# Will this change to a Trainium2 kernel pass its check?

The kernel runs 3 model parts in a row (unet, mamba780, pythia1b) on the 8 cores of one Trainium2 chip. It is written with Tile and Bass and kept as a source tree under src/, which a build step joins into one file. The check builds it, runs it in the instruction-level simulator with the race detector on, and compares the outputs with a reference. The source before the change passes.

## The change

~~~diff
--- a/src/schedule.py
+++ b/src/schedule.py
@@ -25,11 +25,13 @@
     conv.block1(k)
     load.late_dmas(k)
     after_gather(k, 0, k.act)
+    stream.issue_by(k.act, k.sem("w.c"), unet.taps(k, 2, TAPS[2:])[0])
     prep.dmas(k)
     warm(k, 27, k.ps[7])
     conv.convolve1(k)
-    after_gather(k, 0, k.sp)
-    stream.issue(k, unet.L_C2, unet.taps(k, 2, TAPS) + q[:1])
+    after_gather(k, 0, k.sp, k.pool)
+    stream.issue_by(k.pool, k.sem("w.qkv"), pythia.attention(k, "v"))
+    stream.issue(k, unet.L_C2, unet.taps(k, 2, TAPS[:2]) + q[:1])
     conv.block2(k)
     after_sends(k, 1, k.sp, k.act)
     stream.issue(k, unet.L_K, key[:1] + q[1:] + key[1:])
@@ -42,7 +44,7 @@
     conv.block3(k)
     after_gather(k, 2, k.sp)
     first, later = mamba.loads(k)
-    stream.issue(k, mamba.L_U, first + pythia.early(k) + later)
+    stream.issue(k, mamba.L_U, first + pythia.early(k) + later + mamba.output_loads(k))
     after_gather(k, 2, k.pool)
     stream.issue_by(k.pool, k.sem("w.dt"), mamba.dt_loads(k))
     prep.columns(k, k.ps[7])
@@ -60,7 +62,7 @@
     p_prep.keys(k, range(3, 6), (k.ps[0], k.ps[1]), k.ps[7])
 def mamba_stream(k, y0):
     after_gather(k, 4, k.sp)
-    stream.issue(k, mamba.L_O, mamba.output_loads(k) + pythia.values(k) + pythia.up(k, 0) + pythia.up(k, 1))
+    stream.issue(k, pythia.L_VP, pythia.values(k) + pythia.up(k, 0) + pythia.up(k, 1))
     output.own_rows(k, y0)
 def mamba_layer(k, y0):
     b = k.ps
@@ -95,7 +97,7 @@
     k.pool.wait_ge(k.sem("mj.pe"), 6)
     rows.residual(k)
     output.send_rows(k, y0)
-    stream.issue_by(k.pool, k.sem("w.qkv"), pythia.attention(k, "kv"))
+    stream.issue_by(k.pool, k.sem("w.qkv"), pythia.attention(k, "k"))
     rows.repeat(k)
     k.pe.wait_ge(k.sem("mf.ac"), 16)
     ssd.link(k, b[7])
--- a/src/unet/conv.py
+++ b/src/unet/conv.py
@@ -5,6 +5,8 @@
 from src.unet.config import B1, B2, BA, CHUNKS, CUT, G1, G2, GA, POS, S1, S2, TAPS, ZERO
 from src.unet import load
 from src.unet.plan import L_C1, L_C2
+def ready(k, first, third):
+    return [loaded(k, first), loaded(k, first + 1), (k.sem("w.c"), third)]
 def convolve(k, c, w, ready, g, wide, fold, between=None):
     pe, cv = k.pe, k.sem("un.cv")
     def taps(chunks, a, b, begin, end):
@@ -54,8 +56,7 @@
     activate(k, 0, wide, fold, ACT.Silu)
     send(k, 0, "gA")
 def convolve1(k):
-    ready = [loaded(k, L_C1), loaded(k, L_C1 + 1), (k.sem("w.c1"), 48)]
-    convolve(k, 0, k.sb["wc1"], ready, k.sb["gA"], k.ps[4], k.ps[5], load.vectors)
+    convolve(k, 0, k.sb["wc1"], ready(k, L_C1, 48), k.sb["gA"], k.ps[4], k.ps[5], load.vectors)
 def block2(k):
     vec, v, cv = k.sb["vec"], k.dve, k.sem("un.cv")
     wide, fold = k.ps[4][:], k.ps[5][:, 0:128]
@@ -67,7 +68,7 @@
     activate(k, 1, wide, fold, ACT.Silu)
     send(k, 1, "gB")
 def convolve2(k):
-    convolve(k, 1, k.sb["wc2"], [loaded(k, L_C2 + n) for n in range(3)], k.sb["gB"], k.ps[2], k.ps[3])
+    convolve(k, 1, k.sb["wc2"], ready(k, L_C2, 96), k.sb["gB"], k.ps[2], k.ps[3])
 def block3(k):
     s, vec, v, cv, dv = k.sb, k.sb["vec"], k.dve, k.sem("un.cv"), k.sem("un.res")
     v.wait_ge(k.sem("un.h"), 2)
--- a/src/unet/load.py
+++ b/src/unet/load.py
@@ -17,7 +17,7 @@
     for i, name in enumerate(VECTORS[:2]):
         k.act.dma_start(out=s["vrow"][i : i + 1, :], in_=ins[f"unet_{name}"].unsqueeze(0)).then_inc(k.sem("in.v1"), 16)
     load_table(k, SILU)
-    issue_by(k.act, k.sem("w.c1"), taps(k, 1, TAPS[2:])[0])
+    issue_by(k.act, k.sem("w.c"), taps(k, 1, TAPS[2:])[0])
     k.act.wait_ge(k.sem("in.g"), 16)
     k.act.copy(s["groups"][:], s["groups_f"][:]).then_inc(k.sem("in.grp"), 1)
 def late_dmas(k):
--- a/src/unet/plan.py
+++ b/src/unet/plan.py
@@ -54,8 +54,8 @@
     ("ptc", (P, 4, 512), BF, "MA", 12288),
     ("yT", (P, CHUNKS, 384), BF, "YT", 0),
 ]
-L_C1, L_C2, L_Q, L_K, L_QS, L_KS = 0, 2, 5, 6, 7, 8
-LOADS = 9
+L_C1, L_C2, L_Q, L_K, L_QS, L_KS = 0, 2, 4, 5, 6, 7
+LOADS = 8
 def _rows(dst, src):
     by = src.rearrange("(r q) n -> r q n", q=160)
     return [(dst[:, 0:8], src.rearrange("(r q) n -> q r n", q=160)[0:128])] + [(dst[:, 8 + h], by[:, 128 + h : 160 : 2]) for h in range(2)]
~~~

## Review

The diff moves weight loads among queues and renames semaphore w.c1 to w.c, with the v part of w.qkv now issued on its own. This call starts from the names in the diff: where are w.c1, w.qkv, issue_by, stream.issue, loaded, LOADS and the L_ constants used across src?

~~~text
$ grep -rnE 'w\.c1|"w\.c"|w\.qkv|issue_by|stream\.issue|loaded\(|LOADS|L_[A-Z]+[0-9]? *[,=]|L_VP|L_O\b' src
src/mamba/output.py:7:from src.mamba.plan import L_O
src/mamba/output.py:29:    pe.wait_ge(*loaded(k, L_O))
src/mamba/plan.py:5:from src.unet.plan import LOADS as UNET_LOADS
src/mamba/plan.py:33:FIRST = UNET_LOADS
src/mamba/plan.py:34:L_U, L_UX, L_BC, L_BCX, L_KP, L_Z, L_ZX, L_O = range(FIRST, FIRST + 8)
src/mamba/plan.py:35:LOADS = FIRST + 8
src/mamba/prep.py:6:from src.mamba.plan import L_BC, L_BCX, L_U, L_UX, L_Z, L_ZX, vectors
src/mamba/prep.py:69:    for eng, loads in ((k.dve, (L_U, L_UX, L_BC, L_BCX)), (k.act, (L_Z, L_ZX))):
src/mamba/prep.py:71:            eng.wait_ge(*loaded(k, i))
src/pythia/output.py:6:from src.pythia.plan import L_DN0, L_DN1, L_PO
src/pythia/output.py:21:    for load in (L_DN0, L_DN1):
src/pythia/plan.py:3:from src.mamba.plan import L_KP, LOADS as MAMBA_LOADS
src/pythia/plan.py:20:L_VP, L_UP0, L_UP1, L_PO, L_DN0, L_DN1 = range(MAMBA_LOADS, MAMBA_LOADS + 6)
src/pythia/attention.py:4:from src.pythia.plan import L_VP
src/pythia/attention.py:50:    pe.wait_ge(ring(k, L_VP), TURN * (L_VP // RING + 1))
src/pythia/ffn.py:4:from src.pythia.plan import L_UP0, L_UP1
src/pythia/ffn.py:8:    for load in (L_UP0, L_UP1):
src/pythia/qkv.py:8:    pe.wait_ge(k.sem("w.qkv"), 16 * 3)
src/schedule.py:19:    stream.issue(k, unet.L_C1, unet.taps(k, 1, TAPS[:2]))
src/schedule.py:32:    stream.issue(k, unet.L_C2, unet.taps(k, 2, TAPS) + q[:1])
src/schedule.py:35:    stream.issue(k, unet.L_K, key[:1] + q[1:] + key[1:])
src/schedule.py:36:    stream.issue_by(k.act, k.sem("w.v"), unet.value(k))
src/schedule.py:37:    stream.issue_by(k.act, k.sem("w.o"), unet.out(k))
src/schedule.py:41:    stream.issue_by(k.pool, k.sem("w.qkv"), pythia.attention(k, "q"))
src/schedule.py:45:    stream.issue(k, mamba.L_U, first + pythia.early(k) + later)
src/schedule.py:47:    stream.issue_by(k.pool, k.sem("w.dt"), mamba.dt_loads(k))
src/schedule.py:63:    stream.issue(k, mamba.L_O, mamba.output_loads(k) + pythia.values(k) + pythia.up(k, 0) + pythia.up(k, 1))
src/schedule.py:98:    stream.issue_by(k.pool, k.sem("w.qkv"), pythia.attention(k, "kv"))
src/schedule.py:151:    stream.issue(k, pythia.L_PO, pythia.out(k) + pythia.down(k, 0) + pythia.down(k, 1))
src/schedule.py:229:        k.sp.wait_ge(*stream.loaded(k, pythia.L_DN1))
src/common/stream.py:5:def loaded(k, i):
src/common/stream.py:14:def issue_by(eng, sem, parts):
src/unet/plan.py:57:L_C1, L_C2, L_Q, L_K, L_QS, L_KS = 0, 2, 5, 6, 7, 8
src/unet/plan.py:58:LOADS = 9
src/unet/conv.py:7:from src.unet.plan import L_C1, L_C2
src/unet/conv.py:57:    ready = [loaded(k, L_C1), loaded(k, L_C1 + 1), (k.sem("w.c1"), 48)]
src/unet/conv.py:70:    convolve(k, 1, k.sb["wc2"], [loaded(k, L_C2 + n) for n in range(3)], k.sb["gB"], k.ps[2], k.ps[3])
src/unet/load.py:3:from src.common.stream import issue_by
src/unet/load.py:20:    issue_by(k.act, k.sem("w.c1"), taps(k, 1, TAPS[2:])[0])
src/unet/qkv.py:5:from src.unet.plan import L_K, L_KS, L_Q, L_QS
(44 lines in all)
~~~

The grep answered where the names stand: issue_by is at src/common/stream.py line 14, w.qkv is awaited at 48 in src/pythia/qkv.py line 8, and the load numbers chain from unet LOADS, so all later numbers shift by one. This call reads that file: how do load numbers map to ring semaphores, and what does one issue_by add?

~~~text
$ cat -n src/common/stream.py | sed -n '1,40p'
1	RING = 8
2	TURN = 48
3	def ring(k, i):
4	    return k.sem(f"w{i % RING}")
5	def loaded(k, i):
6	    return ring(k, i), TURN * (i // RING + 1)
7	def issue(k, first, loads):
8	    for i, parts in enumerate(loads, first):
9	        assert len(parts) == 3
10	        if i >= RING:
11	            k.sp.wait_ge(ring(k, i), TURN * (i // RING))
12	        for dst, src in parts:
13	            k.sp.dma_start(out=dst, in_=src).then_inc(ring(k, i), 16)
14	def issue_by(eng, sem, parts):
15	    for dst, src in parts:
16	        eng.dma_start(out=dst, in_=src).then_inc(sem, 16)
~~~

The grep gave the issue sites at lines 19 to 151 of src/schedule.py. This call reads the top of that file: in which order do the engines meet the waits and the moved issues, and which guards does after_gather give?

~~~text
$ cat -n src/schedule.py | sed -n '1,80p'
1	from concourse import mybir
2	from src.common import arena, stream
3	from src.common.exchange import GAIN, PIECES, arrival, on_rank0_wait, sends_done
4	from src.common.kernel import BF
5	from src.common.warm import warm
6	from src.common.tables import EXP, GELU, SILU, SQRT, load_table
7	from src.mamba import conv as m_conv, decay, gate, norm, output as m_output, plan as mamba, prep, proj, rows, ssd
8	from src.pythia import attention as p_attention, ffn, norm as p_norm, output as p_output, plan as pythia, prep as p_prep, qkv as p_qkv
9	from src.unet import attention, conv, load, output, plan as unet
10	from src.unet.config import TAPS
11	def after_sends(k, n, *engs):
12	    for eng in engs:
13	        eng.wait_ge(k.sem(f"agl{n}"), PIECES)
14	def after_gather(k, n, *engs):
15	    for eng in engs:
16	        eng.wait_ge(arrival(k, n, "B"), 16 * (n // 2 + 1))
17	def unet_layer(k):
18	    load.dmas(k)
19	    stream.issue(k, unet.L_C1, unet.taps(k, 1, TAPS[:2]))
20	    q, key = unet.query_key(k, "q"), unet.query_key(k, "k")
21	    load.turn(k)
22	    prep.columns_begin(k)
23	    rows.squares_begin(k)
24	    prep.masks(k)
25	    conv.block1(k)
26	    load.late_dmas(k)
27	    after_gather(k, 0, k.act)
28	    prep.dmas(k)
29	    warm(k, 27, k.ps[7])
30	    conv.convolve1(k)
31	    after_gather(k, 0, k.sp)
32	    stream.issue(k, unet.L_C2, unet.taps(k, 2, TAPS) + q[:1])
33	    conv.block2(k)
34	    after_sends(k, 1, k.sp, k.act)
35	    stream.issue(k, unet.L_K, key[:1] + q[1:] + key[1:])
36	    stream.issue_by(k.act, k.sem("w.v"), unet.value(k))
37	    stream.issue_by(k.act, k.sem("w.o"), unet.out(k))
38	    warm(k, 25, k.ps[0])
39	    conv.convolve2(k)
40	    after_sends(k, 1, k.pool)
41	    stream.issue_by(k.pool, k.sem("w.qkv"), pythia.attention(k, "q"))
42	    conv.block3(k)
43	    after_gather(k, 2, k.sp)
44	    first, later = mamba.loads(k)
45	    stream.issue(k, mamba.L_U, first + pythia.early(k) + later)
46	    after_gather(k, 2, k.pool)
47	    stream.issue_by(k.pool, k.sem("w.dt"), mamba.dt_loads(k))
48	    prep.columns(k, k.ps[7])
49	    prep.diagonals(k)
50	    warm(k, 24, k.ps[5])
51	    attention.run(k, p_prep.dmas)
52	    conv.send(k, 3, "gB")
53	    k.pe.wait_ge(k.sem("un.h"), 8)
54	    p_prep.keys(k, range(0, 3), (k.ps[4], k.ps[5]), k.ps[7])
55	    prep.gains(k)
56	    warm(k, 3, k.ps[7])
57	    output.project(k)
58	    prep.late_gains(k)
59	    p_prep.columns(k, k.ps[6])
60	    p_prep.keys(k, range(3, 6), (k.ps[0], k.ps[1]), k.ps[7])
61	def mamba_stream(k, y0):
62	    after_gather(k, 4, k.sp)
63	    stream.issue(k, mamba.L_O, mamba.output_loads(k) + pythia.values(k) + pythia.up(k, 0) + pythia.up(k, 1))
64	    output.own_rows(k, y0)
65	def mamba_layer(k, y0):
66	    b = k.ps
67	    k.pe.wait_ge(k.sem("pk.ac"), 6)
68	    norm.squares(k)
69	    output.turn_rows(k, b[5])
70	    def aside(k):
71	        proj.dt(k, b[0])
72	        norm.sums(k, b[7])
73	    proj.first(k, (b[3], b[1], b[2]), aside)
74	    decay.steps(k, b[0])
75	    norm.spread(k, b[6])
76	    decay.cumulate(k, b[0])
77	    decay.fades(k, 0, b[7], "mn.dv", 1)
78	    decay.fades(k, 1, b[0], "md.dv", 8)
79	    decay.fades(k, 2, b[6], "mn.dv", 2)
80	    m_conv.pad(k)
~~~

Each issued load adds 48 to ring semaphore w(i mod 8), and SP waits for load i-8 before issuing i; issue_by has no such wait, so the c1 and c2 shares of w.c and the early v part rest on engine order. Open hazards: w.c at 48 met by mixed increments; wc2, the v weights and the mamba output weights loaded over live tiles; ring numbers after the shift. Where does src/unet/plan.py place these?

~~~text
$ cat -n src/unet/plan.py | sed -n '1,80p'
1	from concourse import bass
2	from src.common.kernel import BF, F32, P
3	from src.unet.config import CHUNKS, MINE, POS
4	PLAN = [
5	    ("eye", (P, 128), F32, "CONST", 0),
6	    ("groups", (P, 512), BF, "CONST", 512),
7	    ("groups_f", (P, 512), F32, "UA", 14944),
8	    ("eye_bf", (P, 128), BF, "CONST", 2560),
9	    ("ones_bf", (P, 128), BF, "CONST", 2816),
10	    ("wc1", (P, CHUNKS, 3, MINE), BF, "UW", 0),
11	    ("wc2", (P, CHUNKS, 3, MINE), BF, "UW", 9600),
12	    ("wq", (P, CHUNKS, 192), BF, "UW", 19200),
13	    ("wk", (P, CHUNKS, 192), BF, "UW", 23040),
14	    ("wv", (P, CHUNKS, MINE), BF, "UW", 26880),
15	    ("wo", (P, CHUNKS, MINE), BF, "UW", 30080),
16	    ("gA", (P, CHUNKS, POS), BF, "UG", 0),
17	    ("gB", (P, CHUNKS, POS), BF, "UG", 10240),
18	    ("xt", (P, 4, MINE), BF, "UA", 0),
19	    ("x0", (P, 512), BF, "UA", 1280),
20	    ("x1", (P, 128), BF, "UA", 2304),
21	    ("xn0", (P, 512), F32, "UA", 2560),
22	    ("xn1", (P, 128), F32, "UA", 4608),
23	    ("h0", (P, 512), BF, "UA", 5120),
24	    ("h1", (P, 128), BF, "UA", 6144),
25	    ("vrow", (16, MINE), BF, "UA", 6400),
26	    ("vrow4", (16, 128), BF, "UA", 6720),
27	    ("vec", (P, 11, 2), F32, "UA", 6976),
28	    ("gn_st", (P, 12), F32, "UA", 7072),
29	    ("gn_mv", (P, 4), F32, "UA", 7136),
30	    ("gn_gm", (P, 4), F32, "UA", 7168),
31	    ("gn_hi", (P, 4), BF, "CONST", 1536),
32	    ("gn_lo", (P, 4), BF, "CONST", 1568),
33	    ("gn_ms", (P, 2), F32, "CONST", 1600),
34	    ("gn_sc", (P, 2), F32, "UA", 7200),
35	    ("gn_bi", (P, 2), F32, "UA", 7232),
36	    ("brow", (4, 128), BF, "UA", 7264),
37	    ("brv", (1, MINE), BF, "UA", 7520),
38	    ("bcol", (P, 4), F32, "UA", 7840),
39	    ("bvb", (P, MINE), F32, "UA", 7872),
40	    ("q0", (P, 512), BF, "UA", 8512),
41	    ("k0", (P, 512), BF, "UA", 9536),
42	    ("qs", (P, 256), BF, "UA", 10560),
43	    ("ks", (P, 512), BF, "UA", 11072),
44	    ("v0", (P, 4, MINE), BF, "UA", 12096),
45	    ("negm", (P, 3, 4), BF, "UA", 13376),
46	    ("mrow", (P, 512), BF, "UA", 13408),
47	    ("mrowc", (P, 256), BF, "UA", 14432),
48	    ("rec0", (P, 512), F32, "UA", 14944),
49	    ("rec1", (P, 128), F32, "UA", 16992),
50	    ("inv64", (P, 128), BF, "CONST", 3072),
51	    ("warm", (P, 512), BF, "MA", 26496),
52	    ("neghalf", (P, 128), F32, "CONST", 3456),
53	    ("pt", (P, 2, 4, 512), BF, "UG", 0),
54	    ("ptc", (P, 4, 512), BF, "MA", 12288),
55	    ("yT", (P, CHUNKS, 384), BF, "YT", 0),
56	]
57	L_C1, L_C2, L_Q, L_K, L_QS, L_KS = 0, 2, 5, 6, 7, 8
58	LOADS = 9
59	def _rows(dst, src):
60	    by = src.rearrange("(r q) n -> r q n", q=160)
61	    return [(dst[:, 0:8], src.rearrange("(r q) n -> q r n", q=160)[0:128])] + [(dst[:, 8 + h], by[:, 128 + h : 160 : 2]) for h in range(2)]
62	def taps(k, c, js):
63	    return [_rows(k.sb[f"wc{c}"][:, :, j], k.ins[f"unet_w_c{c}"][j]) for j in js]
64	def query_key(k, x):
65	    dst, src, odd = k.sb[f"w{x}"], k.ins[f"unet_w_{x}"], k.rank(k.sp) % 2
66	    return [_rows(dst[:, :, 0:128], src[:, bass.ds(odd * 192, 128)]), _rows(dst[:, :, 128:192], src[:, 128:192])]
67	def value(k):
68	    dst, src, odd = k.sb["wv"], k.ins["unet_w_v"], k.rank(k.act) % 2
69	    return _rows(dst[:, :, 0:128], src[:, bass.ds(odd * 192, 128)]) + _rows(dst[:, :, 128:160], src[:, bass.ds(odd * 32 + 128, 32)])
70	def out(k):
71	    src, wo = k.ins["unet_w_o"], k.sb["wo"]
72	    by = src.rearrange("(k q) n -> q k n", q=320)
73	    last = src.rearrange("(k q) n -> k q n", q=320)[:, 128:192].rearrange("k (x h) n -> k x (h n)", h=2)
74	    return [(wo[:, 0:8:2], by[0:128]), (wo[:, 1:8:2], by[192:320]), (wo[:, 8:10].rearrange("p h n -> p (h n)"), last)]
~~~

The question on ordering is still open for w.c and the wait numbers. This call reads src/unet/conv.py, where a hunk of the diff stands: who waits on the third load, before which convolution, and does the new module function ready clash with the parameter ready of convolve?

~~~text
$ cat -n src/unet/conv.py | sed -n '1,75p'
1	from src.common.exchange import PIECES, arrival, gather160
2	from src.common.groupnorm import DVE_STEPS, combine, moments, moments_both
3	from src.common.kernel import ACT, ALU, BF
4	from src.common.stream import loaded
5	from src.unet.config import B1, B2, BA, CHUNKS, CUT, G1, G2, GA, POS, S1, S2, TAPS, ZERO
6	from src.unet import load
7	from src.unet.plan import L_C1, L_C2
8	def convolve(k, c, w, ready, g, wide, fold, between=None):
9	    pe, cv = k.pe, k.sem("un.cv")
10	    def taps(chunks, a, b, begin, end):
11	        for n, j in enumerate(TAPS):
12	            lo, hi = max(a, 1 - j), min(b, POS + 1 - j)
13	            pe.wait_ge(*ready[n])
14	            for ch in chunks:
15	                mm = pe.matmul(wide[:, lo:hi], w[:, ch, j, 0:128], g[:, ch, lo + j - 1 : hi + j - 1], start=(begin and n + ch == 0),
16	                               stop=(end and n == 2 and ch == 7), skip_group_check=True)
17	        return mm
18	    pe.wait_ge(arrival(k, c, "A"), 16)
19	    taps(range(8), 0, CUT - 1, True, False)
20	    pe.wait_ge(arrival(k, c, "F"), 32)
21	    taps((8, 9), 0, POS, False, False)
22	    pe.wait_ge(arrival(k, c, "B"), 16)
23	    taps(range(8), CUT - 1, POS, False, True).then_inc(cv, 1)
24	    if between:
25	        between(k)
26	    for n, j in enumerate(TAPS):
27	        for ch in range(CHUNKS):
28	            for q in range(4):
29	                lo, hi = max(128 * q, 1 - j), min(128 * q + 128, POS + 1 - j)
30	                mm = pe.matmul(fold[32 * q : 32 * q + 32, lo - 128 * q : hi - 128 * q], w[:, ch, j, 128:160], g[:, ch, lo + j - 1 : hi + j - 1],
31	                               start=(n + ch == 0), stop=(n == 2 and ch == CHUNKS - 1), tile_position=(0, 32 * q))
32	    mm.then_inc(cv, 1)
33	def activate(k, n, src0, src1, func):
34	    s, a, h = k.sb, k.act, k.sem("un.h")
35	    if n:
36	        a.wait_ge(k.sem(f"agl{n - 1}"), PIECES)
37	    a.wait_ge(k.sem("gn.dv"), DVE_STEPS * n + 19)
38	    a.activation(s["h0"][:], src0, func, bias=s["gn_bi"][:, 0:1], scale=s["gn_sc"][:, 0:1]).then_inc(h, 1)
39	    a.wait_ge(k.sem("gn.dv"), DVE_STEPS * n + 20)
40	    a.activation(s["h1"][:], src1, func, bias=s["gn_bi"][:, 1:2], scale=s["gn_sc"][:, 1:2]).then_inc(h, 1)
41	def send(k, n, buf):
42	    gather160(k, n, k.sb[buf], k.sb["h0"][:], k.sb["h1"], CUT, k.sem("un.h"), 2 * n + 2)
43	def block1(k):
44	    s, vec, v, a = k.sb, k.sb["vec"], k.dve, k.act
45	    wide, fold = k.ps[0][:].bitcast(BF)[:, 0:512], k.ps[1][:].bitcast(BF)[:, 0:128]
46	    v.wait_ge(k.sem("in.pe"), 1)
47	    k.pe.wait_ge(k.sem("in.grp"), 1)
48	    moments_both(k, 0, wide, fold)
49	    load.first_vectors(k)
50	    combine(k, 0, vec[:, G1], vec[:, B1], vec[:, ZERO])
51	    a.wait_ge(k.sem("gn.dv"), 2)
52	    a.copy(s["x0"][:], wide)
53	    a.copy(s["x1"][:], fold)
54	    activate(k, 0, wide, fold, ACT.Silu)
55	    send(k, 0, "gA")
56	def convolve1(k):
57	    ready = [loaded(k, L_C1), loaded(k, L_C1 + 1), (k.sem("w.c1"), 48)]
58	    convolve(k, 0, k.sb["wc1"], ready, k.sb["gA"], k.ps[4], k.ps[5], load.vectors)
59	def block2(k):
60	    vec, v, cv = k.sb["vec"], k.dve, k.sem("un.cv")
61	    wide, fold = k.ps[4][:], k.ps[5][:, 0:128]
62	    v.wait_ge(k.sem("in.dv"), 9)
63	    for a, src in enumerate((wide, fold)):
64	        v.wait_ge(cv, 1 + a)
65	        moments(k, 1, a, src, vec[:, S1])
66	    combine(k, 1, vec[:, G2], vec[:, B2], vec[:, S1])
67	    activate(k, 1, wide, fold, ACT.Silu)
68	    send(k, 1, "gB")
69	def convolve2(k):
70	    convolve(k, 1, k.sb["wc2"], [loaded(k, L_C2 + n) for n in range(3)], k.sb["gB"], k.ps[2], k.ps[3])
71	def block3(k):
72	    s, vec, v, cv, dv = k.sb, k.sb["vec"], k.dve, k.sem("un.cv"), k.sem("un.res")
73	    v.wait_ge(k.sem("un.h"), 2)
74	    for a, (out, bank, x) in enumerate((("xn0", k.ps[2][:], "x0"), ("xn1", k.ps[3][:, 0:128], "x1"))):
75	        v.wait_ge(cv, 3 + a)
~~~

The moved output_loads list belongs to the mamba plan, which the grep showed deriving L_O from UNET_LOADS. This call reads src/mamba/plan.py: where do the output weights lie, which tiles share those bytes, and how long is the list that precedes them?

~~~text
$ cat -n src/mamba/plan.py | sed -n '1,80p'
1	from concourse import bass
2	from src.common.arena import pack
3	from src.common.kernel import BF, F32, P
4	from src.mamba.config import BC, CH, CHUNKS, EXTRA, HEADS, LAST, MINE, ROWS, U, WIDTH
5	from src.unet.plan import LOADS as UNET_LOADS
6	KC = CHUNKS + EXTRA
7	PLAN = pack("CONST", 4096, [("tri", (P, 128), F32), ("ones_f", (P, 128), F32), ("mask4", (P, 512), BF), ("mask_f", (P, 512), F32)])
8	PLAN += pack("MW", 0, [("wub", (P, KC, WIDTH), BF), ("wz", (P, KC, MINE), BF), ("wdt", (P, KC, HEADS), BF)])
9	PLAN += pack("CONST", 1632, [("tri_bf", (P, 128), BF), ("dah", (P, 18), BF), ("dal", (P, 18), BF), ("gT24", (P, 3, 32), BF)])
10	PLAN += pack("MO", 0, [("wor", (P, 3, CH), BF)])
11	PLAN += pack("UG", 0, [("rx", (ROWS, 3, CH), BF), ("r24", (96, 2, CH), BF), ("link", (P, 384), BF), ("put2", (P, 2, 128), BF), ("pb", (P, 2, CH), BF),
12	                       ("ssg24", (LAST, 8), F32), ("ssr", (96, 8, 3), F32)])
13	PLAN += pack("UG", 9216, [("yb", (P, 3, 512), BF)])
14	PLAN += pack("UG", 15360, [("p24", (96, 512), BF)])
15	PLAN += pack("MA", 7680, [("rb", (P, 3, CH), BF)])
16	PLAN += pack("UA", 6400, [
17	    ("E", (P, 18, 128), BF), ("vald", (P, 3, MINE), BF), ("vald2", (P, 2, MINE), BF), ("S1", (P, MINE), BF), ("S2", (P, MINE), BF),
18	    ("ysum", (P, 2, MINE), F32)])
19	PLAN += pack("UA", 19456, [("wcol", (P, 10), BF), ("pick", (P, 80), BF)])
20	PLAN += pack("UA", 2560, [("xrow", (LAST, CH), BF), ("xres", (P, 12, LAST), BF)])
21	PLAN += pack("MA", 0, [("sq", (P, CHUNKS, 384), BF)])
22	PLAN += pack("MA", 0, [("sz", (P, 3, MINE), BF), ("mg", (P, 3, MINE), BF), ("gT", (P, 3, 384), BF), ("sqj", (P, MINE), BF)])
23	PLAN += pack("MA", 7680, [("Rb", (P, 384), F32), ("uS", (P, 5, 392), BF), ("valT", (P, 3, 384), BF), ("putT", (P, 384), BF), ("getT", (P, 384), BF)])
24	PLAN += pack("MA", 16992, [
25	    ("dg", (P, 20, 128), BF), ("dskip", (P, 3, 128), BF), ("mvrow", (17, 128), BF), ("trow", (4, 640), BF), ("brow3", (1, 18), BF),
26	    ("gcol", (P, 17), F32), ("tapc", (P, 20), F32), ("b18", (P, 18), F32), ("skc", (P, 3), F32), ("rst", (P, 3), F32),
27	    ("dx", (P, 18), F32), ("dl", (P, 18), F32), ("dt", (P, 18), F32), ("da", (P, 18), F32), ("na", (P, 6), F32), ("nrl", (P, 18), F32),
28	    ("tot", (P, 18), F32), ("er", (P, 18), F32), ("de", (P, 18), F32), ("et", (P, 18), F32), ("ssq", (P, 3), F32),
29	    ("rs", (96, 3), F32), ("rs24", (24, 1), F32), ("pickx", (P, 80), F32),
30	    ("f2", (P, 12), F32), ("f3", (P, 6), F32)])
31	PLAN += pack("UG", 12288, [("pb2", (P, CH), BF)])
32	PLAN += pack("MA", 16992, [("rxs", (96, 3, 512), BF), ("vald3", (P, MINE), BF)])
33	FIRST = UNET_LOADS
34	L_U, L_UX, L_BC, L_BCX, L_KP, L_Z, L_ZX, L_O = range(FIRST, FIRST + 8)
35	LOADS = FIRST + 8
36	def _rows(dst, src):
37	    by = src.rearrange("(r q) n -> r q n", q=160)
38	    return [(dst[:, 0:8], src.rearrange("(r q) n -> q r n", q=160)[0:128])] + [(dst[:, 8 + h], by[:, 128 + h : 160 : 2]) for h in range(2)]
39	def _extra(dst, src):
40	    last = src[1408:1440].rearrange("(c h) n -> c h n", h=2)
41	    return [(dst[:, 10], src[1280:1408]), (dst[0:96, 11], src[1440:1536]), (dst[0:16, 12:14], last)]
42	def loads(k):
43	    wub, w = k.sb["wub"], {x: k.ins[f"mamba780_w_{x}"] for x in "zu"}
44	    mine = w["u"][:, bass.ds(k.rank(k.sp) * MINE, MINE)]
45	    out = []
46	    for dst, src in ((wub[:, :, U:BC], mine), (wub[:, :, BC:WIDTH], w["u"][:, 3072:3328]), (k.sb["wz"], w["z"])):
47	        out += [_rows(dst, src[0:1280]), _extra(dst, src)]
48	    return out[:4], out[4:]
49	def dt_loads(k):
50	    dst, src = k.sb["wdt"], k.ins["mamba780_w_dt"]
51	    return _rows(dst, src[0:1280]) + _extra(dst, src)
52	def output_loads(k):
53	    by = k.ins["mamba780_w_o"].rearrange("(m p) n -> p m n", p=128)
54	    return [[(k.sb["wor"][:, m], by[:, m]) for m in range(3)]]
55	def vectors(k):
56	    s, ins = k.sb, {x: k.ins[f"mamba780_{x}"] for x in ("g_a", "taps", "dt_bias", "a_log", "skip", "g_o")}
57	    g, r = ins["g_a"], s["mvrow"]
58	    by = g[0:1280].rearrange("(r q) -> r q", q=160)
59	    out = [(r[0:8, :], by[:, 0:128], False)]
60	    out += [(r[8 + h : 9 + h, :].rearrange("o (r c) -> o r c", r=8), by[:, 128 + h : 160 : 2].unsqueeze(0), True) for h in range(2)]
61	    out += [(r[10:11, :], g[1280:1408].unsqueeze(0), False), (r[11:12, 0:96], g[1440:1536].unsqueeze(0), False)]
62	    out += [(r[12 + h : 13 + h, 0:16], g[1408 + h : 1440 : 2].unsqueeze(0), True) for h in range(2)]
63	    out += [(r[14:17, :], ins["g_o"].rearrange("(m p) -> m p", p=128), False)]
64	    mine = ins["taps"][:, bass.ds(k.rank(k.act) * MINE, MINE)]
65	    out += [(s["trow"][:, 0:384], mine, False), (s["trow"][:, 384:640], ins["taps"][:, 3072:3328], False)]
66	    return out + [(s["brow3"][:, 6 * i : 6 * i + 6], ins[x].unsqueeze(0), False) for i, x in enumerate(("dt_bias", "a_log", "skip"))]
~~~

The attention v weights now load after gather 0 and the ring number L_VP follows from the mamba LOADS. This call reads src/pythia/plan.py, named by the first grep: where do the q, k and v parts lie, how many parts has each, and what are early and values?

~~~text
$ cat -n src/pythia/plan.py | sed -n '1,80p'
1	from src.common.arena import pack
2	from src.common.kernel import BF, F32, P
3	from src.mamba.plan import L_KP, LOADS as MAMBA_LOADS
4	from src.pythia.config import CHUNKS, HEAD, NROWS, OWN, TOK, UP
5	PLAN = pack("PK", 0, [("kT", (P, 2, TOK, 128), BF), ("pwq", (P, CHUNKS, HEAD), BF), ("pwk", (P, CHUNKS, HEAD), BF), ("pwv", (P, CHUNKS, HEAD), BF),
6	                      ("vp", (P, TOK, HEAD), BF)])
7	PLAN += pack("MA", 0, [("kp", (P, TOK, HEAD), BF)])
8	PLAN += pack("UW", 0, [("wup", (P, CHUNKS, 128 * UP), BF)])
9	PLAN += [("wdown", (P, UP, 2048), BF, "MW", 0), ("pwo", (P, 2, 2048), BF, "MW", 32768)]
10	PLAN += pack("SPARE", 3584, [("prow", (NROWS, 128), BF), ("pcol", (P, NROWS), F32), ("rot", (64, 64), BF)])
11	PLAN += pack("UA", 1280, [("y2row", (TOK, 2048), BF)])
12	PLAN += pack("UA", 6400, [
13	    ("xT", (P, CHUNKS, TOK), BF), ("ha", (P, CHUNKS, TOK), BF), ("hm", (P, CHUNKS, TOK), BF), ("pgain", (P, 4, CHUNKS, TOK), BF), ("pt1", (P, CHUNKS, TOK), BF),
14	    ("xf", (P, OWN, TOK), F32), ("xsq", (P, OWN, TOK), BF), ("xh", (P, OWN, TOK), BF), ("rsb", (P, TOK), F32), ("lnm", (P, TOK), F32), ("lnr", (P, TOK), F32),
15	    ("dgs", (TOK, TOK), F32), ("qk", (P, 2, 2, TOK), BF), ("vT", (P, 2, TOK), F32), ("prod", (P, 2, TOK), F32), ("sS", (P, TOK), F32),
16	    ("pe1", (TOK, 130), BF), ("pT", (P, TOK), BF), ("dg2", (TOK, 2, TOK), F32), ("rp", (P, 2, TOK), F32), ("mixT", (P, 2, TOK), BF),
17	    ("upb", (P, UP, TOK), F32), ("hid", (P, UP, TOK), BF), ("eye8", (P, 128), BF)])
18	PLAN += pack("MA", 0, [("rv", (P, 8, 2 * TOK), F32), ("po", (P, CHUNKS, TOK), F32), ("ysl", (P, 2, TOK), F32),
19	                          ("y2s", (TOK, HEAD), BF), ("smx", (TOK, 4), F32)])
20	L_VP, L_UP0, L_UP1, L_PO, L_DN0, L_DN1 = range(MAMBA_LOADS, MAMBA_LOADS + 6)
21	def _thirds(dst, src, cuts):
22	    return [(dst[:, a:b], src[:, a:b]) for a, b in zip(cuts, cuts[1:])]
23	def _rows(x):
24	    return x.rearrange("(k p) n -> p k n", p=128)
25	def early(k):
26	    past = k.ins["pythia1b_k_past"].rearrange("b o s e -> s (b o) e")
27	    return [_thirds(k.sb["kp"], past, (0, 8, 16, 24))]
28	def attention(k, names):
29	    return [(k.sb[f"pw{x}"][:], _rows(k.ins[f"pythia1b_w_{x}"])) for x in names]
30	def values(k):
31	    return [_thirds(k.sb["vp"], k.ins["pythia1b_v_past"].rearrange("b o s e -> s (b o) e"), (0, 8, 16, 24))]
32	def up(k, half):
33	    cuts = (0, 3, 6, 8) if half == 0 else (8, 11, 14, 16)
34	    return [_thirds(k.sb["wup"], _rows(k.ins["pythia1b_w_up"]), cuts)]
35	def down(k, half):
36	    cuts = (0, 2, 3, 4) if half == 0 else (4, 6, 7, 8)
37	    return [_thirds(k.sb["wdown"], _rows(k.ins["pythia1b_w_down"]), cuts)]
38	def out(k):
39	    o, w = _rows(k.ins["pythia1b_w_o"]), k.sb["pwo"]
40	    return [[(w[:, 0], o[:, 0]), (w[:, 1, 0:1024], o[:, 1, 0:1024]), (w[:, 1, 1024:2048], o[:, 1, 1024:2048])]]
~~~

The plans show that after the change load numbers 8 to 15 fill the mamba list with the output load as number 15, and L_VP becomes 16; wc2 starts at UW 9600, in the region where wup of pythia is also placed from byte 0, wor is at MO 0 and pwv in PK. Open: base addresses and w.c at 48 with 96 pending. Where are regions MO, PK, UW, MA, MW placed, and do other lines use these or a literal ring semaphore?

~~~text
$ grep -rnE '"(MO|PK|UW|MA|MW|SPARE|YT)"|"w[0-9]"|def (arrival|sem|gather160)|"(wor|pwv|wc2|pwk|vp|kT)"|\bwor\b' src
src/mamba/output.py:33:            mm = pe.matmul(bank[32 * n : 32 * n + 32, :], s["gT24"][:, m], s["wor"][:, m, 512 * n : 512 * n + 512], start=(m == 0), stop=(m == 2),
src/mamba/rows.py:44:        mm = pe.matmul(bank[:], s["gT"][:, m, 128 * i : 128 * i + 128], s["wor"][:, m, 512 * n : 512 * n + 512], start=(m == 0), stop=(m == 2))
src/mamba/plan.py:8:PLAN += pack("MW", 0, [("wub", (P, KC, WIDTH), BF), ("wz", (P, KC, MINE), BF), ("wdt", (P, KC, HEADS), BF)])
src/mamba/plan.py:10:PLAN += pack("MO", 0, [("wor", (P, 3, CH), BF)])
src/mamba/plan.py:15:PLAN += pack("MA", 7680, [("rb", (P, 3, CH), BF)])
src/mamba/plan.py:21:PLAN += pack("MA", 0, [("sq", (P, CHUNKS, 384), BF)])
src/mamba/plan.py:22:PLAN += pack("MA", 0, [("sz", (P, 3, MINE), BF), ("mg", (P, 3, MINE), BF), ("gT", (P, 3, 384), BF), ("sqj", (P, MINE), BF)])
src/mamba/plan.py:23:PLAN += pack("MA", 7680, [("Rb", (P, 384), F32), ("uS", (P, 5, 392), BF), ("valT", (P, 3, 384), BF), ("putT", (P, 384), BF), ("getT", (P, 384), BF)])
src/mamba/plan.py:24:PLAN += pack("MA", 16992, [
src/mamba/plan.py:32:PLAN += pack("MA", 16992, [("rxs", (96, 3, 512), BF), ("vald3", (P, MINE), BF)])
src/mamba/plan.py:54:    return [[(k.sb["wor"][:, m], by[:, m]) for m in range(3)]]
src/pythia/plan.py:5:PLAN = pack("PK", 0, [("kT", (P, 2, TOK, 128), BF), ("pwq", (P, CHUNKS, HEAD), BF), ("pwk", (P, CHUNKS, HEAD), BF), ("pwv", (P, CHUNKS, HEAD), BF),
src/pythia/plan.py:6:                      ("vp", (P, TOK, HEAD), BF)])
src/pythia/plan.py:7:PLAN += pack("MA", 0, [("kp", (P, TOK, HEAD), BF)])
src/pythia/plan.py:8:PLAN += pack("UW", 0, [("wup", (P, CHUNKS, 128 * UP), BF)])
src/pythia/plan.py:9:PLAN += [("wdown", (P, UP, 2048), BF, "MW", 0), ("pwo", (P, 2, 2048), BF, "MW", 32768)]
src/pythia/plan.py:10:PLAN += pack("SPARE", 3584, [("prow", (NROWS, 128), BF), ("pcol", (P, NROWS), F32), ("rot", (64, 64), BF)])
src/pythia/plan.py:18:PLAN += pack("MA", 0, [("rv", (P, 8, 2 * TOK), F32), ("po", (P, CHUNKS, TOK), F32), ("ysl", (P, 2, TOK), F32),
src/pythia/plan.py:31:    return [_thirds(k.sb["vp"], k.ins["pythia1b_v_past"].rearrange("b o s e -> s (b o) e"), (0, 8, 16, 24))]
src/pythia/attention.py:13:            mm = pe.matmul(bank_t[:, b : b + 1], s["kT"][:, m, b], qk[:, 0, m, b : b + 1], start=(b + m == 0), stop=(b == TOK - 1 and m == 1), skip_group_check=True)
src/pythia/attention.py:53:            mm = pe.matmul(bank[:, TOK * m + b : TOK * m + b + 1], s["vp"][:, b, 128 * m : 128 * m + 128], s["pT"][:, b : b + 1],
src/pythia/qkv.py:3:WEIGHTS = ("pwq", "pwk", "pwv")
src/pythia/prep.py:42:        a.activation(s["kT"][:, m, b0 : b0 + 8].rearrange("p b s -> p (b s)"), bank, ACT.Copy, scale=SCALE).then_inc(ka, 1)
src/common/exchange.py:8:def arrival(k, n, piece):
src/common/exchange.py:10:def gather160(k, n, buf, wide, fold, cut, sem, value):
src/common/kernel.py:20:    def sem(self, name):
src/unet/plan.py:10:    ("wc1", (P, CHUNKS, 3, MINE), BF, "UW", 0),
src/unet/plan.py:11:    ("wc2", (P, CHUNKS, 3, MINE), BF, "UW", 9600),
src/unet/plan.py:12:    ("wq", (P, CHUNKS, 192), BF, "UW", 19200),
src/unet/plan.py:13:    ("wk", (P, CHUNKS, 192), BF, "UW", 23040),
src/unet/plan.py:14:    ("wv", (P, CHUNKS, MINE), BF, "UW", 26880),
src/unet/plan.py:15:    ("wo", (P, CHUNKS, MINE), BF, "UW", 30080),
src/unet/plan.py:51:    ("warm", (P, 512), BF, "MA", 26496),
src/unet/plan.py:54:    ("ptc", (P, 4, 512), BF, "MA", 12288),
src/unet/plan.py:55:    ("yT", (P, CHUNKS, 384), BF, "YT", 0),
src/unet/conv.py:70:    convolve(k, 1, k.sb["wc2"], [loaded(k, L_C2 + n) for n in range(3)], k.sb["gB"], k.ps[2], k.ps[3])
~~~

The shared semaphore w.c now takes 48 from the c1 part and 48 from the c2 part, both issued by ACT, with PE waiting for 48. This call asks the docs: in which order do DMA transfers of one queue complete, and what does the race detector say of a wait that a later increment can also meet?

~~~text
$ grep -rnE '([Ss]emaphore race|same queue|in order|out of order|FIFO|race detect|complet.*order|order.*complet)' docs
(library or docs, not printed)
~~~

The region grep listed no literal ring semaphore in src outside stream.py, one reader pair for wor in mamba/output.py line 33 and rows.py line 44, but no base addresses. The documentation search pointed to docs/trainium-docs/engines/05-dma-engines.md line 97, on queues and completion order. Can a later transfer of the ACT queue raise w.c before an earlier one has finished?

~~~text
$ cat -n docs/trainium-docs/engines/05-dma-engines.md | sed -n '95,150p'
(library or docs, not printed)
~~~

The placement question remained open after the region grep, since it named only offsets inside regions. This call reads src/common/arena.py, imported as pack by both plans: where do the regions MO, PK, UW, MA and MW begin, and does any other region reach the bytes of wor, pwv or wc2?

~~~text
$ cat -n src/common/arena.py | sed -n '1,60p'
1	from contextlib import contextmanager
2	from src.common.kernel import BF, F32, P
3	BASE, END = 16640, 229344
4	SIZES = dict(CONST=8192, UW=33280, UG=23040, UA=19968, MO=9216, PK=49152, MA=27648, MW=29696, YT=7680, SPARE=4832)
5	START, _at = {}, BASE
6	for _name, _size in SIZES.items():
7	    START[_name] = _at
8	    _at += _size
9	assert _at <= END and not any(x % 256 for x in START.values()), START
10	def pack(region, byte, tensors):
11	    rows = []
12	    for name, shape, dtype in tensors:
13	        size = 2 if dtype == BF else 4
14	        for n in shape[1:]:
15	            size *= n
16	        rows.append((name, shape, dtype, region, byte))
17	        byte += (size + 31) // 32 * 32
18	    assert byte <= SIZES[region], (region, name, byte)
19	    return rows
20	def place(k, plan):
21	    for name, shape, dtype, region, byte in plan:
22	        k.sb[name] = k.nc.alloc_sbuf_tensor_at(name, list(shape), dtype, offset=START[region] + byte)
23	def banks(k):
24	    for i in range(8):
25	        k.ps[i] = k.nc.alloc_psum_tensor(f"bank{i}", [P, 512], F32)
26	@contextmanager
27	def section(k, name, ready=(), engines=("pe", "act", "dve", "pool", "sp")):
28	    k.sb.touched, k.ps.touched, done = frozenset(), frozenset(), {}
29	    with k.tc.tile_critical(name=name, done=done):
30	        yield
31	        tiles = [t[:] for t in (*(k.sb[n] for n in sorted(k.sb.touched)), *(k.ps[i] for i in sorted(k.ps.touched)))]
32	        for e in engines:
33	            fin = k.sem(f"{name}.{e}")
34	            getattr(k, e).nop().then_inc(fin, 1)
35	            done[(fin, 1)] = tiles
36	        for sem, tensors in ready:
37	            done[(k.sem(sem), 1)] = [t[:] for t in tensors]
~~~

The arena shows disjoint regions, with wor filling all 9216 bytes of MO; the DMA page says a transfer on an HWDGE queue, such as ACT's, uses up to 16 independently finishing engines, each engine used posts its own increment, and the shares of unused engines are posted at once. Thus c2 shares could reach w.c before c1 data ends. How do the library and its race detector treat one semaphore raised by several pending DMAs of one queue?

~~~text
$ grep -rnE '([Ss]emaphore race|semaphore_race|SemaphoreRace|different increments|increments? (of|from) (different|other|several|two|another)|could (also )?be (met|satisfied)|same (DMA |HWDGE |issuing )?(queue|ring).*(order|semaphore|increment)|DMAs? .*same semaphore|semaphore.*(ambiguous|unordered|in-flight|in flight))' lib/concourse
(library or docs, not printed)
~~~

The last pattern was malformed, so how the detector treats pending transfers of one queue stays open, as do the last readers before the early pwv load and the end of the PK residents. A remaining question is whether the check reports the mixed w.c increments or accepts the order of the ACT queue.

## Verdict

1. The change moves the third wc2 load to ACT, the v part, on Pool as before, to an earlier place after gather 0, the wor load to the list from number 8, and shifts ring numbers by one.
2. Ring numbers: unet LOADS 8, then 4 + 1 + 2 loads give 8 to 14, the output load is 15 = L_O, and L_VP is 16. The counts in stream.py lines 6 and 11 agree; closed.
3. Memory: wc1 ends at 9600 where wc2 begins, and wc2 ends at 19200 where wq begins (unet/plan.py lines 10 to 12). MO holds wor alone, and pwv has its own bytes in PK; arena.py lines 4 to 8 keep regions apart. Closed as far as the printed plans show.
4. w.qkv: qkv.py line 8 waits for 48, the total of q, k and v; closed.
5. w.c: before, w.c1 took 3 x 16 = 48 from the third wc1 tap and the wc2 tap had its ring semaphore. Now both taps raise w.c, 96 in all, and convolve1 waits for 48. ACT issues the second three after gather 0 arrival "B" (schedule.py line 27), with no wait for the first 48. The shares of a transfer that ACT issues (HWDGE) come from engines that finish independently, and the shares of unused engines are posted at once (DMA page, lines 147 to 150), so second-tap increments can fill the 48 while wc1 data is pending. This weighs most; the detector's rule was not read. Likely outcome: a semaphore race.

Forecast: semaphore race.

## The check

~~~text
tile_stack_unet_mamba780_pythia1b.py: 39 modules, 1897 lines
E   concourse.bass_interp.WorkerRaceCondition: Worker process crashed during simulation: 1 (exit code 1), 2 (exit code 1), 4 (exit code 1), 6 (exit code 1), 7 (exit code 1), 8 (exit code 1)
E   Worker 1 raised bass_rust.SemaphoreRace: PE (I-452) waits for semaphore $104 w_c >= 48, which can be met by Activation (I-267) (incremented it to 16), Activation (I-268) (incremented it to 32), Activation (I-269) (incremented it to 48) and also by Activation (I-386) (incremented it to 64), Activation (I-387) (incremented it to 80), Activation (I-388) (incremented it to 96): on hardware the wait may pass after either.
E   (The other workers' errors are in this exception's `raised`, and on stderr.)
1 failed
~~~

## Finding the cause

The run answered the open question: the race detector names w_c at 48 as reachable by I-267 to I-269 and by I-386 to I-388. The cure is likely one semaphore per convolution. This call reads src/common/kernel.py, where the region grep placed def sem at line 20: is a new name allocated on demand, and is there a limit?

~~~text
$ cat -n src/common/kernel.py | sed -n '1,60p'
1	from concourse import mybir
2	BF, F32 = mybir.dt.bfloat16, mybir.dt.float32
3	ACT = mybir.ActivationFunctionType
4	ALU = mybir.AluOpType
5	AXIS = mybir.AxisListType
6	P = 128
7	CORES = 8
8	class Placed(dict):
9	    touched = frozenset()
10	    def __getitem__(self, name):
11	        self.touched = self.touched | {name}
12	        return super().__getitem__(name)
13	class Kernel:
14	    def __init__(self, tc, ins, outs):
15	        nc = tc.nc
16	        self.tc, self.nc = tc, nc
17	        self.ins, self.outs = {n: x[:] for n, x in ins.items()}, [x[:] for x in outs]
18	        self.pe, self.act, self.dve, self.pool, self.sp = nc.tensor, nc.scalar, nc.vector, nc.gpsimd, nc.sync
19	        self.sb, self.ps, self.sems, self._rank = Placed(), Placed(), {}, {}
20	    def sem(self, name):
21	        if name not in self.sems:
22	            self.sems[name] = self.tc.alloc_semaphore(name.replace(".", "_"))
23	        return self.sems[name]
24	    def rank(self, eng):
25	        if id(eng) not in self._rank:
26	            self._rank[id(eng)] = eng.partition_id()
27	        return self._rank[id(eng)]
~~~

This call looks at the changed tree for each place that the cure must touch: which lines name w.c, which call ready, and does a line other than those in src/schedule.py, src/unet/load.py and src/unet/conv.py wait on or raise this semaphore?

~~~text
$ grep -rnE '"w\.c|ready\(|agl[0-9]|in\.v1|def reset|clear' src
src/schedule.py:28:    stream.issue_by(k.act, k.sem("w.c"), unet.taps(k, 2, TAPS[2:])[0])
src/unet/conv.py:8:def ready(k, first, third):
src/unet/conv.py:9:    return [loaded(k, first), loaded(k, first + 1), (k.sem("w.c"), third)]
src/unet/conv.py:59:    convolve(k, 0, k.sb["wc1"], ready(k, L_C1, 48), k.sb["gA"], k.ps[4], k.ps[5], load.vectors)
src/unet/conv.py:71:    convolve(k, 1, k.sb["wc2"], ready(k, L_C2, 96), k.sb["gB"], k.ps[2], k.ps[3])
src/unet/attention.py:105:        v.wait_ge(k.sem("agl2"), PIECES)
src/unet/load.py:18:        k.act.dma_start(out=s["vrow"][i : i + 1, :], in_=ins[f"unet_{name}"].unsqueeze(0)).then_inc(k.sem("in.v1"), 16)
src/unet/load.py:20:    issue_by(k.act, k.sem("w.c"), taps(k, 1, TAPS[2:])[0])
src/unet/load.py:60:    v.wait_ge(k.sem("in.v1"), 32)
~~~

The reads showed that k.sem allocates a name on demand, with no limit in those lines, and that the pattern found "w.c" in lines of three files: schedule.py 28, load.py 20 and conv.py 9. The patch gives each convolution its own semaphore. Does the check pass with w.c1 and w.c2, each counted to 48?

The message names PE I-452, the wait of convolve1 for w_c at 48 (src/unet/conv.py lines 9 and 59). ACT raises w.c by 3 x 16 = 48 for the third tap of wc1 (src/unet/load.py line 20) and by a further 48 for the third tap of wc2 (src/schedule.py line 28), I-386 to I-388. The second three are issued after gather 0, while nothing holds them until the first three have landed. Increments come from separate DMA engines, so shares of the second three can complete the 48 before all wc1 data is in SBUF. The change set this off by renaming w.c1 to w.c and issuing the wc2 tap on that same semaphore.

~~~diff
--- a/src/schedule.py
+++ b/src/schedule.py
@@ -25,7 +25,7 @@
     conv.block1(k)
     load.late_dmas(k)
     after_gather(k, 0, k.act)
-    stream.issue_by(k.act, k.sem("w.c"), unet.taps(k, 2, TAPS[2:])[0])
+    stream.issue_by(k.act, k.sem("w.c2"), unet.taps(k, 2, TAPS[2:])[0])
     prep.dmas(k)
     warm(k, 27, k.ps[7])
     conv.convolve1(k)
--- a/src/unet/conv.py
+++ b/src/unet/conv.py
@@ -6,7 +6,7 @@
 from src.unet import load
 from src.unet.plan import L_C1, L_C2
 def ready(k, first, third):
-    return [loaded(k, first), loaded(k, first + 1), (k.sem("w.c"), third)]
+    return [loaded(k, first), loaded(k, first + 1), (k.sem(third), 48)]
 def convolve(k, c, w, ready, g, wide, fold, between=None):
     pe, cv = k.pe, k.sem("un.cv")
     def taps(chunks, a, b, begin, end):
@@ -56,7 +56,7 @@
     activate(k, 0, wide, fold, ACT.Silu)
     send(k, 0, "gA")
 def convolve1(k):
-    convolve(k, 0, k.sb["wc1"], ready(k, L_C1, 48), k.sb["gA"], k.ps[4], k.ps[5], load.vectors)
+    convolve(k, 0, k.sb["wc1"], ready(k, L_C1, "w.c1"), k.sb["gA"], k.ps[4], k.ps[5], load.vectors)
 def block2(k):
     vec, v, cv = k.sb["vec"], k.dve, k.sem("un.cv")
     wide, fold = k.ps[4][:], k.ps[5][:, 0:128]
@@ -68,7 +68,7 @@
     activate(k, 1, wide, fold, ACT.Silu)
     send(k, 1, "gB")
 def convolve2(k):
-    convolve(k, 1, k.sb["wc2"], ready(k, L_C2, 96), k.sb["gB"], k.ps[2], k.ps[3])
+    convolve(k, 1, k.sb["wc2"], ready(k, L_C2, "w.c2"), k.sb["gB"], k.ps[2], k.ps[3])
 def block3(k):
     s, vec, v, cv, dv = k.sb, k.sb["vec"], k.dve, k.sem("un.cv"), k.sem("un.res")
     v.wait_ge(k.sem("un.h"), 2)
--- a/src/unet/load.py
+++ b/src/unet/load.py
@@ -17,7 +17,7 @@
     for i, name in enumerate(VECTORS[:2]):
         k.act.dma_start(out=s["vrow"][i : i + 1, :], in_=ins[f"unet_{name}"].unsqueeze(0)).then_inc(k.sem("in.v1"), 16)
     load_table(k, SILU)
-    issue_by(k.act, k.sem("w.c"), taps(k, 1, TAPS[2:])[0])
+    issue_by(k.act, k.sem("w.c1"), taps(k, 1, TAPS[2:])[0])
     k.act.wait_ge(k.sem("in.g"), 16)
     k.act.copy(s["groups"][:], s["groups_f"][:]).then_inc(k.sem("in.grp"), 1)
 def late_dmas(k):
~~~

The semaphore race on w_c should disappear, because each wait for 48 then has exactly the three increments of 16 of its own tap. The other moved loads are likely clean, so the check likely passes; the early pwv load is the part least covered by lines that were read.

~~~text
tile_stack_unet_mamba780_pythia1b.py: 39 modules, 1897 lines
Relative error of output 0 in the simulator: 2.766e-03
Relative error of output 1 in the simulator: 4.553e-03
Relative error of output 2 in the simulator: 5.439e-03
1 passed
~~~

The fix was run again with one part left out at a time (lines of the changed kernel):
- src/schedule.py:28: needed; without it: E   concourse.bass_interp.DeadlockException: Deadlock detected!
- src/unet/conv.py:9: needed; without it: E   TypeError: expected ScalarInput (int | RuntimeValue | RegisterHandle | Register64Pair | RegisterHandles), got str
- src/unet/conv.py:59: needed; without it: E   AttributeError: 'int' object has no attribute 'replace'
- src/unet/conv.py:71: needed; without it: E   AttributeError: 'int' object has no attribute 'replace'
- src/unet/load.py:20: needed; without it: E   concourse.bass_interp.DeadlockException: Deadlock detected!

## Why

The changed kernel fails on semaphore w.c. ACT raises it by 48 for the third tap of wc1 (src/unet/load.py line 20) and by 48 more for the third tap of wc2 (src/schedule.py line 28), while convolve1 makes PE wait for 48. The wait for gather 0 ahead of the second three is no wait on w.c. SemaphoreRace named both I-267 to I-269 and I-386 to I-388 as able to meet that wait. With w.c1 and w.c2 apart, each awaited at 48, and the other moved loads kept, the check passed.

In this kernel, the wait for the third tap of wc1 failed when the third-tap loads of wc2 raised the same semaphore with no wait for the first three between, and held when only its own three loads raised it.

Read before the verdict: src/common/stream.py:1-40, src/schedule.py:1-80, src/unet/plan.py:1-80, src/unet/conv.py:1-75, src/mamba/plan.py:1-80, src/pythia/plan.py:1-80, docs/trainium-docs/engines/05-dma-engines.md:95-150, src/common/arena.py:1-60.
